# Will this change to a Trainium2 kernel pass its check?

The kernel runs 4 model parts in a row (moonenc, mixerb, ret350, qwenmoe) on the 8 cores of one Trainium2 chip. It is written with Tile and Bass and kept as a source tree under src/, which a build step joins into one file. The check builds it, runs it in the instruction-level simulator with the race detector on, and compares the outputs with a reference. The source before the change passes.

## The change

~~~diff
--- a/src/schedule.py
+++ b/src/schedule.py
@@ -25,6 +25,7 @@
         pid = nc.sync.partition_id()
         consts.make(k)
         moon_start.load_rows(k, pid)
+        k.stream.pump("setup")
         mixer_start.load_rows(k, pid)
         moon_start.pads(k)
         moon_start.widen(k)
@@ -53,7 +54,9 @@
     todo = steps(k, ins, outs)
     for stage in STAGES:
         arena.enter(stage)
-        k.stream.pump(stage)
-        for step in todo.get(stage, ()):
-            step()
+        with tc.nc.named_scope(stage):
+            if stage != "setup":
+                k.stream.pump(stage)
+            for step in todo.get(stage, ()):
+                step()
 
~~~

## Review

No result has been printed yet; the change moves the setup pump behind consts.make and the moon row loads, still ahead of the mixer row loads, and wraps each stage in a named scope. What does src/schedule.py hold around these two places, and what runs in the setup stage?

~~~text
$ cat -n src/schedule.py | sed -n '1,70p'
1	from src.common import consts, rank0
2	from src.common.arena import Arena, Buf
3	from src.common.base import BF16
4	from src.common.kernel import Kernel
5	from src.common.stream import Stream
6	from src.mixerb import channel_mlp, norm, plan as mixer_plan, start as mixer_start, token_mix
7	from src.moonenc import attention, mlp, out_proj, plan as moon_plan, qkv, start as moon_start
8	from src.qwenmoe import attention as qwen_attention, out_proj as qwen_out, plan as qwen_plan, qkv as qwen_qkv, start as qwen_start
9	from src.ret350 import mlp as ret_mlp, out_proj as ret_out, plan as ret_plan, qkvg, retention, start as ret_start
10	STAGES = ["setup", *moon_plan.STAGES, *mixer_plan.STAGES, *ret_plan.STAGES, *qwen_plan.STAGES, "end"]
11	SHARDS = ret_plan.SHARDS | qwen_plan.SHARDS
12	def hand_over_bufs():
13	    return [
14	        Buf("y0", (80, 416), BF16, "mx.norm", "mx.tok"),
15	        Buf("y1", (80, 768), BF16, "mx.chan", "rt.core"),
16	        Buf("y2", (64, 1024), BF16, "rt.mlp", "qw.attn"),
17	        Buf("y0all", (80, 8, 416), BF16, "mx.tok", "mx.chan"),
18	        Buf("y1all", (80, 8, 768), BF16, "rt.core", "rt.out"),
19	        Buf("y2all", (64, 8, 1024), BF16, "qw.attn", "qw.out"),
20	    ]
21	def steps(k, ins, outs):
22	    nc = k.nc
23	    store = lambda i, first, blocks: rank0.store_rows(k, outs[i], k.buf(f"y{i}all")[:], k.buf(f"y{i}")[:], first, blocks)
24	    def setup():
25	        pid = nc.sync.partition_id()
26	        consts.make(k)
27	        moon_start.load_rows(k, pid)
28	        mixer_start.load_rows(k, pid)
29	        moon_start.pads(k)
30	        moon_start.widen(k)
31	    out = {"setup": [setup]}
32	    for i in range(2):
33	        for s, f in (("qkv", qkv.emit), ("attn", attention.emit), ("out", out_proj.emit), ("mlp", mlp.emit)):
34	            out[f"m{i}.{s}"] = [lambda f=f, i=i: f(k, i)]
35	    out["m1.qkv"] += [lambda: ret_start.tables(k), lambda: ret_start.fade(k), lambda: mixer_start.reorder(k)]
36	    out["mx.norm"] = [lambda: nc.scalar.copy(k.buf("y0")[:], k.buf("m.x")[:]), lambda: norm.emit(k)]
37	    out["mx.tok"] = [lambda: token_mix.emit(k), lambda: store(0, 0, 5)]
38	    out["mx.chan"] = [lambda: channel_mlp.emit(k)]
39	    out["rt.qkvg"] = [lambda: qkvg.emit(k)]
40	    out["rt.core"] = [lambda: retention.emit(k), lambda: store(1, 0, 5), lambda: qwen_start.emit(k)]
41	    out["rt.out"] = [lambda: ret_out.emit(k)]
42	    out["rt.mlp"] = [lambda: ret_mlp.emit(k)]
43	    out["qw.qkv"] = [lambda: qwen_qkv.emit(k)]
44	    out["qw.attn"] = [lambda: qwen_attention.emit(k), lambda: store(2, 128, 4)]
45	    out["qw.out"] = [lambda: qwen_out.emit(k)]
46	    return out
47	def run(tc, stack, ins, outs):
48	    bufs = consts.bufs("setup", "end") + hand_over_bufs()
49	    bufs += moon_plan.bufs() + mixer_plan.bufs() + ret_plan.bufs() + qwen_plan.bufs()
50	    loads = moon_plan.loads(ins) + mixer_plan.loads(ins) + ret_plan.loads(ins) + qwen_plan.loads(ins)
51	    arena = Arena(tc, stack, bufs, STAGES)
52	    k = Kernel(tc, ins, outs, arena, Stream(tc.nc, arena, loads))
53	    todo = steps(k, ins, outs)
54	    for stage in STAGES:
55	        arena.enter(stage)
56	        k.stream.pump(stage)
57	        for step in todo.get(stage, ()):
58	            step()
~~~

src/schedule.py lines 54 to 58 pump a stage before its steps, so setup loads formerly came before consts.make and both load_rows; the change puts them between lines 27 and 28. How does src/common/stream.py decide which loads a pump issues, and on which queue?

~~~text
$ cat -n src/common/stream.py | sed -n '1,80p'
1	from dataclasses import dataclass
2	@dataclass(frozen=True)
3	class Load:
4	    stage: str
5	    buf: str
6	    index: tuple
7	    src: object
8	class Stream:
9	    def __init__(self, nc, arena, loads):
10	        self.nc, self.arena = nc, arena
11	        self.loads = list(loads)
12	    def pump(self, stage):
13	        for x in self.loads:
14	            if x.stage == stage:
15	                self.nc.sync.dma_start(out=self.arena.get(x.buf)[x.index], in_=x.src)
~~~

src/common/stream.py lines 12 to 15 issue each load of the stage on nc.sync through arena.get, with no explicit wait. How does src/common/arena.py place and open the buffers that those loads write?

~~~text
$ cat -n src/common/arena.py | sed -n '1,80p'
1	from dataclasses import dataclass
2	from src.common.base import PSUM, nbytes
3	SBUF_BYTES = 205 * 1024
4	BANK_BYTES = 2048
5	BANKS = 8
6	ALIGN = 64
7	@dataclass(frozen=True)
8	class Buf:
9	    name: str
10	    shape: tuple
11	    dtype: object
12	    first: str
13	    last: str
14	    @property
15	    def size(self):
16	        n = nbytes(self.dtype)
17	        for d in self.shape[1:]:
18	            n *= d
19	        return -(-n // ALIGN) * ALIGN
20	def solve(bufs, stages):
21	    at = {s: i for i, s in enumerate(stages)}
22	    placed, offsets = [], {}
23	    for b in sorted(bufs, key=lambda b: (-b.size, at[b.first])):
24	        assert b.name not in offsets and at[b.first] <= at[b.last], b
25	        taken = sorted((o, o + p.size) for o, p in placed if at[p.first] <= at[b.last] and at[b.first] <= at[p.last])
26	        offset = 0
27	        for low, high in taken:
28	            if offset + b.size <= low:
29	                break
30	            offset = max(offset, high)
31	        placed.append((offset, b))
32	        offsets[b.name] = offset
33	    return offsets, max(o + p.size for o, p in placed)
34	class Arena:
35	    def __init__(self, tc, stack, bufs, stages):
36	        self.bufs = {b.name: b for b in bufs}
37	        self.stages = stages
38	        self.offsets, self.used = solve(bufs, stages)
39	        assert self.used <= SBUF_BYTES, f"the plan needs {self.used} of {SBUF_BYTES} bytes"
40	        self.sbuf = stack.enter_context(tc.tile_pool(name="arena", bufs=1))
41	        self.psum = stack.enter_context(tc.tile_pool(name="banks", bufs=1, space=PSUM))
42	        self.stage = stages[0]
43	        self.live, self.count = {}, 0
44	    def enter(self, stage):
45	        self.stage = stage
46	    def get(self, name):
47	        b, at = self.bufs[name], self.stages.index
48	        assert at(b.first) <= at(self.stage) <= at(b.last), f"{name} used in {self.stage}, planned {b.first}..{b.last}"
49	        if name not in self.live:
50	            tag = name.replace(".", "_")
51	            self.live[name] = self.sbuf.tile(list(b.shape), b.dtype, name=tag, tag=tag, offset=self.offsets[name])
52	        return self.live[name]
53	    def bank(self, first, shape, dtype):
54	        self.count += 1
55	        tag = f"bank{first}_{self.count}"
56	        return self.psum.tile(list(shape), dtype, name=tag, tag=tag, offset=first * BANK_BYTES)
~~~

src/common/arena.py places buffers at offsets by stage lifetimes and creates each tile at its first get, so the order of first gets may decide tile release. Which queues does src/moonenc/start.py hold?

~~~text
$ cat -n src/moonenc/start.py | sed -n '1,60p'
1	from src.common.tokens import own_rows
2	from src.moonenc.config import HEAD, KP, LAYERS, PAD, VPAD
3	def load_rows(k, pid):
4	    for name, src in (("m.x16", "moonenc_x"), ("m.cos", "moonenc_cos"), ("m.sin", "moonenc_sin")):
5	        for rows, part in own_rows(k.ins[src], pid):
6	            k.nc.sync.dma_start(out=k.buf(name)[rows], in_=part)
7	def pads(k):
8	    for i in range(LAYERS):
9	        p = f"m{i}."
10	        k.nc.gpsimd.memset(k.buf(p + "qk")[:], 0.0)
11	        k.nc.gpsimd.memset(k.buf(p + "qk")[:, 1, :, HEAD : HEAD + 1], 1.0)
12	        k.nc.gpsimd.memset(k.buf(p + "v")[:, :, HEAD:VPAD], 1.0)
13	        k.nc.gpsimd.memset(k.buf(p + "hT")[96 : KP + 1], 1.0)
14	def widen(k):
15	    k.nc.vector.tensor_copy(k.buf("m.x")[:], k.buf("m.x16")[:])
~~~

src/schedule.py line 28 calls the mixer load_rows, which line 6 imports from src/mixerb. What does it write, and on which queue?

~~~text
$ cat -n src/mixerb/start.py | sed -n '1,60p'
1	from src.common.base import CORES
2	from src.common.tokens import PLACES, block_rows, own_rows
3	def load_rows(k, pid):
4	    for rows, part in own_rows(k.ins["mixerb_b_td0"].unsqueeze(1), pid):
5	        k.nc.sync.dma_start(out=k.buf("mx.btd16")[rows], in_=part)
6	def reorder(k):
7	    nc = k.nc
8	    nc.vector.tensor_copy(k.buf("mx.btd")[:], k.buf("mx.btd16")[:])
9	    src, dst = k.buf("mx.wtd"), k.buf("mx.wtdp")
10	    for m, (token, count, step, first) in enumerate(PLACES):
11	        part = src[:, :, token : token + CORES * count].rearrange("p c (r a h) -> h p c r a", r=CORES, h=step)[first]
12	        nc.gpsimd.tensor_copy(dst[:, :, :, block_rows(m)], part)
~~~

Both load_rows use nc.sync. src/schedule.py line 50 takes loads from src/moonenc/plan.py. Which of them carry the stage setup, and what are the lifetimes of their buffers?

~~~text
$ cat -n src/moonenc/plan.py | sed -n '1,75p'
1	from src.common.arena import Buf
2	from src.common.base import BF16, CORES, F32
3	from src.common.norms import SCRATCH
4	from src.common.stream import Load
5	from src.common.tokens import BLOCK, BLOCKS, ROWS
6	from src.moonenc.config import HC, HEAD, HEADS, HIDDEN, KC, KP, LAYERS, PAD, PAIRS, TURNED, VPAD, WIDTH
7	PARTS = ("qkv", "attn", "out", "mlp")
8	STAGES = [f"m{i}.{s}" for i in range(LAYERS) for s in PARTS]
9	def bufs():
10	    out = [
11	        Buf("m.x", (ROWS, WIDTH), F32, "setup", "mx.tok"),
12	        Buf("m.x16", (ROWS, WIDTH), BF16, "setup", "m0.qkv"),
13	        Buf("m.cos", (ROWS, TURNED // 2), BF16, "setup", "m1.qkv"),
14	        Buf("m.sin", (ROWS, TURNED // 2), BF16, "setup", "m1.qkv"),
15	    ]
16	    for i in range(LAYERS):
17	        p = f"m{i}."
18	        start = "setup"
19	        out += [
20	            Buf(p + "wqkv", (KP, 3, KC, WIDTH), BF16, start, p + "qkv"),
21	            Buf(p + "wo", (KP, KC, WIDTH), BF16, start, p + "out"),
22	            Buf(p + "wup", (KP + 1, KC, HIDDEN), BF16, start, p + "mlp"),
23	            Buf(p + "wdown", (128, HC, WIDTH), BF16, start, p + "mlp"),
24	            Buf(p + "bdown", (1, WIDTH), BF16, start, p + "mlp"),
25	            Buf(p + "ga", (KP, KC), BF16, start, p + "qkv"),
26	            Buf(p + "gm", (KP, KC), BF16, start, p + "mlp"),
27	            Buf(p + "scratch", (ROWS, SCRATCH), F32, start, p + "mlp"),
28	            Buf(p + "hn", (ROWS, WIDTH), BF16, p + "qkv", p + "mlp"),
29	            Buf(p + "hT", (KP + 1, KC, ROWS), BF16, "setup", p + "mlp"),
30	            Buf(p + "qk", (ROWS, 2, HEADS, PAD), BF16, "setup", p + "attn"),
31	            Buf(p + "v", (ROWS, HEADS, VPAD), BF16, "setup", p + "attn"),
32	            Buf(p + "turn", (ROWS, 4, HEADS, TURNED // 2), F32, p + "qkv", p + "qkv"),
33	            Buf(p + "kT", (128, BLOCK, PAIRS, BLOCKS), BF16, p + "qkv", p + "attn"),
34	            Buf(p + "qT", (128, PAIRS, ROWS), BF16, p + "qkv", p + "attn"),
35	            Buf(p + "kTall", (128, CORES * BLOCK, PAIRS, BLOCKS), BF16, p + "qkv", p + "attn"),
36	            Buf(p + "vall", (128, BLOCKS, HEADS, VPAD), BF16, p + "qkv", p + "attn"),
37	            Buf(p + "qmT", (128, PAIRS, ROWS), BF16, p + "attn", p + "attn"),
38	            Buf(p + "pT", (128, HEADS, BLOCKS, ROWS), BF16, p + "attn", p + "attn"),
39	            Buf(p + "sum", (ROWS, HEADS), F32, p + "attn", p + "attn"),
40	            Buf(p + "mix", (ROWS, WIDTH), BF16, p + "attn", p + "out"),
41	            Buf(p + "mixT", (KP, KC, ROWS), BF16, p + "out", p + "out"),
42	            Buf(p + "hidT", (128, HC, ROWS), BF16, p + "mlp", p + "mlp"),
43	        ]
44	    return out
45	def loads(ins):
46	    g = lambda name, i: ins["moonenc_" + name][i]
47	    rows = lambda w: w.rearrange("(p c) n -> p c n", c=KC)
48	    gain = lambda v: v.rearrange("(p c) -> p c", c=KC)
49	    whole = (slice(None),)
50	    out = []
51	    for i in range(LAYERS):
52	        p, s = f"m{i}.", "setup"
53	        out += [Load(s, p + "ga", whole, gain(g("g_a", i)))]
54	        out += [Load(s, p + "wqkv", (slice(None), j), rows(g(n, i))) for j, n in enumerate(("w_q", "w_k", "w_v"))]
55	        out += [
56	            Load(s, p + "wo", whole, rows(g("w_o", i))),
57	            Load(s, p + "gm", whole, gain(g("g_m", i))),
58	            Load(s, p + "wup", (slice(0, KP),), rows(g("w_up", i))),
59	            Load(s, p + "wup", (slice(KP, KP + 1), KC - 1), g("b_up", i).unsqueeze(0)),
60	            Load(s, p + "wdown", whole, g("w_down", i).rearrange("(c p) n -> p c n", p=128)),
61	            Load(s, p + "bdown", whole, g("b_down", i).unsqueeze(0)),
62	        ]
63	    return out
~~~

src/moonenc/plan.py line 52 puts the moon loads in setup. The effect of named_scope is not known from the lines of src/ printed so far. Where do the libraries define named_scope or read the scope it sets?

~~~text
$ grep -rnE 'named_scope|enter_named|exit_named' lib/concourse
(library or docs, not printed)
~~~

The scope code stands in lib/concourse/bass.py lines 1833 to 1860. Does entering or leaving a scope emit instructions or change anything besides a name?

~~~text
$ cat -n lib/concourse/bass.py | sed -n '1780,1858p'
(library or docs, not printed)
~~~

The lines of lib/concourse/bass.py show that a scope goes through private enter and leave calls on the sync engine that may or may not return an instruction, so emission is not yet settled. Does docs/ say anything on named scopes in a Tile program, such as a limit on nesting, order or scheduling?

~~~text
$ grep -rnE '[Nn]amed.?scope|named_scope|partition_id|DMA (lane|queue|ring)s?' docs
(library or docs, not printed)
~~~

docs/ returned no scope line in its list. The grep over lib/concourse pointed to lib/concourse/kernels/custom_comms/quad_alltoall.py line 1004, where library code opens a scope through the Tile context. Is it opened around Tile instructions, as in the changed loop?

~~~text
$ cat -n lib/concourse/kernels/custom_comms/quad_alltoall.py | sed -n '960,1019p'
(library or docs, not printed)
~~~

Library code opens the same scope around Tile waits. src/schedule.py line 50 also takes loads from src/mixerb/plan.py. Does the lifetime of each mixer buffer written by a setup load cover the place where the pump now stands, and mx.btd16 with it?

~~~text
$ cat -n src/mixerb/plan.py | sed -n '1,56p'
1	from src.common.arena import Buf
2	from src.common.base import BF16, F32
3	from src.common.norms import SCRATCH
4	from src.common.stream import Load
5	from src.common.tokens import BLOCKS, ROWS, every_row
6	from src.mixerb.config import C_HID, HC, KC, PER_CORE, T_HID, TC, TOKENS, WIDTH
7	STAGES = ["mx.norm", "mx.tok", "mx.chan"]
8	def bufs():
9	    return [
10	        Buf("mx.x", (ROWS, WIDTH), F32, "mx.norm", "mx.chan"),
11	        Buf("mx.gt", (ROWS, WIDTH), BF16, "setup", "mx.norm"),
12	        Buf("mx.bt", (ROWS, WIDTH), BF16, "setup", "mx.norm"),
13	        Buf("mx.h", (ROWS, WIDTH), F32, "mx.norm", "mx.norm"),
14	        Buf("mx.h16", (ROWS, WIDTH), BF16, "mx.norm", "mx.tok"),
15	        Buf("mx.scratch", (ROWS, SCRATCH), F32, "mx.norm", "mx.chan"),
16	        Buf("mx.hch", (128, BLOCKS, PER_CORE), BF16, "mx.norm", "mx.tok"),
17	        Buf("mx.wtu", (128, BLOCKS, T_HID), BF16, "setup", "mx.tok"),
18	        Buf("mx.btu", (1, T_HID), BF16, "setup", "mx.tok"),
19	        Buf("mx.wtd", (128, TC, TOKENS), BF16, "setup", "mx.norm"),
20	        Buf("mx.wtdp", (128, TC, 8, ROWS), BF16, "setup", "mx.tok"),
21	        Buf("mx.btd16", (ROWS, 1), BF16, "setup", "mx.norm"),
22	        Buf("mx.btd", (ROWS, 1), F32, "setup", "mx.chan"),
23	        Buf("mx.thidT", (128, TC, PER_CORE), BF16, "mx.tok", "mx.tok"),
24	        Buf("mx.tm", (ROWS, 8, PER_CORE), BF16, "mx.tok", "mx.chan"),
25	        Buf("mx.tmall", (ROWS, 8, PER_CORE), BF16, "mx.tok", "mx.chan"),
26	        Buf("mx.gc", (128, KC), BF16, "setup", "mx.chan"),
27	        Buf("mx.bc", (128, KC), BF16, "setup", "mx.chan"),
28	        Buf("mx.hn", (ROWS, WIDTH), BF16, "mx.chan", "mx.chan"),
29	        Buf("mx.hT", (128, KC, ROWS), BF16, "mx.chan", "mx.chan"),
30	        Buf("mx.wup", (128, KC, C_HID), BF16, "setup", "mx.chan"),
31	        Buf("mx.bup", (1, C_HID), BF16, "setup", "mx.chan"),
32	        Buf("mx.wdown", (128, HC, WIDTH), BF16, "setup", "mx.chan"),
33	        Buf("mx.bdown", (1, WIDTH), BF16, "setup", "mx.chan"),
34	        Buf("mx.hidT", (128, HC, ROWS), BF16, "mx.chan", "mx.chan"),
35	    ]
36	def loads(ins):
37	    g = lambda name: ins["mixerb_" + name]
38	    whole, s = (slice(None),), "setup"
39	    row, cols = (lambda v: v.unsqueeze(0)), (lambda v: v.rearrange("(p c) -> p c", c=KC))
40	    out = [
41	        Load(s, "mx.gt", whole, g("g_t0").partition_broadcast(ROWS)),
42	        Load(s, "mx.bt", whole, g("b_t0").partition_broadcast(ROWS)),
43	        Load(s, "mx.wtd", whole, g("w_td0").rearrange("(c p) n -> p c n", p=128)),
44	    ]
45	    out += [Load(s, "mx.wtu", (slice(None), m), every_row(g("w_tu0"), m)) for m in range(BLOCKS)]
46	    return out + [
47	        Load(s, "mx.btu", whole, row(g("b_tu0"))),
48	        Load(s, "mx.gc", whole, cols(g("g_c0"))),
49	        Load(s, "mx.bc", whole, cols(g("b_c0"))),
50	        Load(s, "mx.wup", whole, g("w_c0up").rearrange("(p c) n -> p c n", c=KC)),
51	        Load(s, "mx.bup", whole, row(g("b_c0up"))),
52	        Load(s, "mx.wdown", whole, g("w_c0down").rearrange("(c p) n -> p c n", p=128)),
53	        Load(s, "mx.bdown", whole, row(g("b_c0down"))),
54	    ]
~~~

The lifetimes of the mixer buffers that the setup loads write start at setup, and so does that of mx.btd16. The docs grep pointed to docs/trainium-docs/programming-models/02-tile.md line 259. How are DMA waits tracked?

~~~text
$ cat -n docs/trainium-docs/programming-models/02-tile.md | sed -n '240,285p'
(library or docs, not printed)
~~~

02-tile.md line 245 has Tile derive read and write dependencies from a record of tile accesses. By line 259, a wait on one engine's instruction can stand in for that engine's earlier waits on other engines, but not for its waits on DMA queues. Still open is the instruction, if any, that a scope emits on sync. Does the changed kernel pass?

## Verdict

1. The change traces the setup loads after consts.make and the moon row loads and before the mixer row loads, and opens a named scope around each stage. Later stages still pump before their steps.
2. Memory: solve in arena.py places buffers by stage lifetimes, not by first get. The moon and mixer load targets and the row targets have lifetimes that begin at setup (moonenc/plan.py 12 to 30, mixerb/plan.py 11 to 33), so they are disjoint and the assert in get holds.
3. Reads before loads: widen follows the x16 load, and reorder, in m1.qkv, follows the loads of mx.wtd and mx.btd16. pads writes qk, v and hT, which no setup load listed in the two plans writes. Tile derives read and write dependencies from a record of tile accesses (02-tile.md 245), and these loads still precede their readers in trace order.
4. Sync queue: both load_rows and the pump use nc.sync. Setup loads fill fresh tiles and wait on no compute, so no cycle follows from the new order.
5. Scope: the risk that weighs most. quad_alltoall.py 1004 opens it around a Tile wait. The body of the enter and leave calls was not seen, so an emitted instruction stays open, but likely it is a label. The kernel likely passes.

Forecast: passes.

## The check

~~~text
tile_stack_moonenc_mixerb_ret350_qwenmoe.py: 40 modules, 1044 lines
Relative error of output 0 in the simulator: 4.070e-03
Relative error of output 1 in the simulator: 4.966e-03
Relative error of output 2 in the simulator: 7.353e-03
Relative error of output 3 in the simulator: 8.129e-03
1 passed
~~~

## What the pass rests on

The run passed with four relative errors below one percent, so the setup pump traced before m0.qkv did suffice. If the loads were traced after the first reader, which would report the unwritten read: the build in lib/concourse, or the simulator?

~~~text
$ grep -rnE '[Uu]ninit|before (it is|being) written|never written|read before|unwritten' lib/concourse
(library or docs, not printed)
~~~

As it now stands, where do the pump and the m0.qkv step list lie in src/schedule.py?

~~~text
$ cat -n src/schedule.py | sed -n '21,63p'
21	def steps(k, ins, outs):
22	    nc = k.nc
23	    store = lambda i, first, blocks: rank0.store_rows(k, outs[i], k.buf(f"y{i}all")[:], k.buf(f"y{i}")[:], first, blocks)
24	    def setup():
25	        pid = nc.sync.partition_id()
26	        consts.make(k)
27	        moon_start.load_rows(k, pid)
28	        k.stream.pump("setup")
29	        mixer_start.load_rows(k, pid)
30	        moon_start.pads(k)
31	        moon_start.widen(k)
32	    out = {"setup": [setup]}
33	    for i in range(2):
34	        for s, f in (("qkv", qkv.emit), ("attn", attention.emit), ("out", out_proj.emit), ("mlp", mlp.emit)):
35	            out[f"m{i}.{s}"] = [lambda f=f, i=i: f(k, i)]
36	    out["m1.qkv"] += [lambda: ret_start.tables(k), lambda: ret_start.fade(k), lambda: mixer_start.reorder(k)]
37	    out["mx.norm"] = [lambda: nc.scalar.copy(k.buf("y0")[:], k.buf("m.x")[:]), lambda: norm.emit(k)]
38	    out["mx.tok"] = [lambda: token_mix.emit(k), lambda: store(0, 0, 5)]
39	    out["mx.chan"] = [lambda: channel_mlp.emit(k)]
40	    out["rt.qkvg"] = [lambda: qkvg.emit(k)]
41	    out["rt.core"] = [lambda: retention.emit(k), lambda: store(1, 0, 5), lambda: qwen_start.emit(k)]
42	    out["rt.out"] = [lambda: ret_out.emit(k)]
43	    out["rt.mlp"] = [lambda: ret_mlp.emit(k)]
44	    out["qw.qkv"] = [lambda: qwen_qkv.emit(k)]
45	    out["qw.attn"] = [lambda: qwen_attention.emit(k), lambda: store(2, 128, 4)]
46	    out["qw.out"] = [lambda: qwen_out.emit(k)]
47	    return out
48	def run(tc, stack, ins, outs):
49	    bufs = consts.bufs("setup", "end") + hand_over_bufs()
50	    bufs += moon_plan.bufs() + mixer_plan.bufs() + ret_plan.bufs() + qwen_plan.bufs()
51	    loads = moon_plan.loads(ins) + mixer_plan.loads(ins) + ret_plan.loads(ins) + qwen_plan.loads(ins)
52	    arena = Arena(tc, stack, bufs, STAGES)
53	    k = Kernel(tc, ins, outs, arena, Stream(tc.nc, arena, loads))
54	    todo = steps(k, ins, outs)
55	    for stage in STAGES:
56	        arena.enter(stage)
57	        with tc.nc.named_scope(stage):
58	            if stage != "setup":
59	                k.stream.pump(stage)
60	            for step in todo.get(stage, ()):
61	                step()
~~~

In the schedule above, the pump is at line 28 and the m0.qkv step list is made at lines 33 to 35. In src/common/transposes.py, how does gained use the gain tile m0.ga?

~~~text
$ cat -n src/common/transposes.py | sed -n '1,30p'
1	from src.common.base import ALU
2	def strided(nc, out, x, ident, chunks):
3	    rows = x.shape[0]
4	    for k in range(chunks):
5	        nc.tensor.transpose(out[:, k, :], x[:, k::chunks], ident[0:rows, 0:rows])
6	def gained(nc, out, ps, gain, bias=None):
7	    spread = lambda v: v.unsqueeze(2).to_broadcast(list(ps.shape))
8	    nc.vector.tensor_tensor(out, ps, spread(gain), op=ALU.mult)
9	    if bias is not None:
10	        nc.vector.tensor_tensor(out, out, spread(bias), op=ALU.add)
~~~

The grep pointed to lib/concourse/bass_interp_rust.pyi lines 453 to 465, which state that a read of unwritten bytes raises while check_uninitialized_reads is on, as it is by default, and src/schedule.py line 28 now holds the setup pump. Does the kernel fail when that pump is traced after qkv.emit of m0.qkv instead?

The moved pump at src/schedule.py line 28 is still traced before qkv.emit of m0.qkv, the step that reads m0.ga and m0.wqkv. The patch issues the same loads, in the same stage order, just after that step. The loads of m0.ga and m0.wqkv then likely become writes that wait for the earlier reads, so gained, at src/common/transposes.py line 8, reads m0.ga before anything has written it, and the simulator's check of unwritten reads should stop the run.

~~~diff
--- a/src/schedule.py
+++ b/src/schedule.py
@@ -25,7 +25,6 @@
         pid = nc.sync.partition_id()
         consts.make(k)
         moon_start.load_rows(k, pid)
-        k.stream.pump("setup")
         mixer_start.load_rows(k, pid)
         moon_start.pads(k)
         moon_start.widen(k)
@@ -33,6 +32,7 @@
     for i in range(2):
         for s, f in (("qkv", qkv.emit), ("attn", attention.emit), ("out", out_proj.emit), ("mlp", mlp.emit)):
             out[f"m{i}.{s}"] = [lambda f=f, i=i: f(k, i)]
+    out["m0.qkv"] += [lambda: k.stream.pump("setup")]
     out["m1.qkv"] += [lambda: ret_start.tables(k), lambda: ret_start.fade(k), lambda: mixer_start.reorder(k)]
     out["mx.norm"] = [lambda: nc.scalar.copy(k.buf("y0")[:], k.buf("m.x")[:]), lambda: norm.emit(k)]
     out["mx.tok"] = [lambda: token_mix.emit(k), lambda: store(0, 0, 5)]
~~~

Bad read: the kernel likely builds, and the simulator should stop on an uninitialized read of tile m0_ga at src/common/transposes.py line 8, or of m0_wqkv in the matmuls of the same step.

~~~text
tile_stack_moonenc_mixerb_ret350_qwenmoe.py: 40 modules, 1044 lines
E   concourse.bass_interp.WorkerFailure: Worker process crashed during simulation: 1 (exit code 1), 2 (exit code 1), 3 (exit code 1), 4 (exit code 1), 5 (exit code 1), 6 (exit code 1), 7 (exit code 1), 8 (exit code 1)
E   Worker 1 raised RuntimeError: Attempt to read data for sbuf tensor m0_ga_170 (id: 21) accessed memory that's uninitialized [len(self.mem_ids) = 157]
E   caused by RuntimeError: in instruction I-171: OpDebugInfo(OpDebugInfoData { op_name: None, tensorizer_id: None, filename: Some("tile_stack_moonenc_mixerb_ret350_qwenmoe.py"), lineno: Some(193), bass_funcname: Some("common_transposes__gained"), kernel_name: Some("test_tile_stack_moonenc_mixerb_ret350_qwenmoe:timed_kernel/m0.qkv"), 
E   (The other workers' errors are in this exception's `raised`, and on stderr.)
1 failed
~~~

## Why

The change passes with the setup loads still traced ahead of their first readers: in src/schedule.py the pump stands at line 28 in the setup step, before the m0.qkv stage, where gained in src/common/transposes.py reads m0.ga. The run with the pump moved behind qkv.emit of m0.qkv bears this out: worker 1 raised on an uninitialized read of m0_ga in gained, as forecast. The runs do not isolate the pump's place between the two load_rows calls, nor the named scopes, which stood in the passing and the failing kernel alike. They also do not show which wait orders each load before its reader. In these runs, the kernel held with the setup loads traced before qkv.emit of m0.qkv and failed with them traced after it.

Read before the verdict: src/schedule.py:1-70, src/common/stream.py:1-80, src/common/arena.py:1-80, src/moonenc/start.py:1-60, src/mixerb/start.py:1-60, src/moonenc/plan.py:1-75, lib/concourse/bass.py:1780-1858, lib/concourse/kernels/custom_comms/quad_alltoall.py:960-1019, src/mixerb/plan.py:1-56, docs/trainium-docs/programming-models/02-tile.md:240-285.
